# Will this change to a Trainium2 kernel pass its check?

The kernel runs 3 model parts in a row (fnetb, mingru, cerebras) on the 8 cores of one Trainium2 chip. It is written with Tile and Bass and kept as a source tree under src/, which a build step joins into one file. The check builds it, runs it in the instruction-level simulator with the race detector on, and compares the outputs with a reference. The source before the change passes.

## The change

~~~diff
--- a/src/common/blocks.py
+++ /dev/null
@@ -1,5 +0,0 @@
-RANKS = 8
-FIRST = 2
-def of(rank):
-    return (rank + RANKS - FIRST) % RANKS
-
--- a/src/common/exchange.py
+++ b/src/common/exchange.py
@@ -1,6 +1,5 @@
 from concourse.libnrt import PhysicalAddress
 from concourse.replica_groups import get_dma_mask_from_physical, logical_to_physical_core_id
-from src.common import blocks
 from src.common.tick import Tick, wait
 ARMS = 128
 def route(arm, rank):
@@ -60,16 +59,16 @@
         to = by(arm, rank)
         self.core.POOL.remote_dma(theirs, mine, arrived.sem, self.read.sem, **to)
         return engines(to)
-    def fan_out(self, arrived, theirs, mine, await_=(), calm=False):
+    def fan_out(self, arrived, theirs, mine, await_=()):
         G, transfer = self.core.POOL, self.transfer
         def send(arm, rank):
-            return sum(transfer(arm, r, arrived, theirs, mine(r), share_out) for r in range(8)) if rank == blocks.FIRST else 0
+            return sum(transfer(arm, r, arrived, theirs, mine(r), share_out) for r in range(8)) if rank == 0 else 0
         def landed(rank):
-            if calm and rank == blocks.FIRST:
-                G.nop().then_inc(self.calm.sem, 1)
             for tick in await_:
                 G.wait_ge(tick.sem, 8)
         return self.arms(send, landed if await_ else None)
+    def calm_down(self):
+        self.arms(lambda arm, rank: 0, lambda rank: self.core.POOL.nop().then_inc(self.calm.sem, 1) if rank else None)
     def to_root(self, i, theirs, mine):
         G, arrived = self.core.POOL, self.root[i]
         send = lambda arm, rank: self.transfer(arm, 0, arrived, theirs(rank), mine)
@@ -82,10 +81,10 @@
         send = lambda arm, rank: self.transfer(arm, rank ^ 1, self.hello, t[:, 8:16], t[:, 0:8])
         def landed(rank):
             c.POOL.wait_ge(self.hello.sem, 16)
-            if rank != blocks.FIRST:
+            if rank == 0:
                 c.POOL.nop().then_inc(self.calm.sem, 1)
         self.arms(send, landed)
-        c.marks["rows"] = (self.calm, self.calm.arrives(1))
+        c.marks["calm"] = (self.calm, self.calm.arrives(1))
         c.holds(c.dve, t)
         c.holds(c.pool, t)
 
--- a/src/fnetb/tables.py
+++ b/src/fnetb/tables.py
@@ -1,5 +1,4 @@
 from concourse import bass
-from src.common import blocks
 from src.common.tick import wait
 def load(core):
     c, mem, ins = core, core.mem, core.ins
@@ -10,8 +9,8 @@
         at = slice(512 * i, 512 * i + 512)
         for j, (name, eng) in enumerate((("cos_t", c.SP), ("sin_t", c.ACT))):
             half = pids[eng] % 2
-            for slot, rank in ((0, pids[eng]), (1, pids[eng] + 1 - half * 2)):
-                source = ins[f"fnetb_{name}"][bass.ds(blocks.of(rank) * 128, 128), at]
+            for slot, first in ((0, half * 128), (1, (1 - half) * 128)):
+                source = ins[f"fnetb_{name}"][bass.ds(first, 128), at]
                 c.table[i].by(eng.dma_start(out=mem[name][:, slot, at], in_=source), 16)
             n = 2 * i + j
             k = slice(2 * n, 2 * n + 2)
@@ -20,7 +19,7 @@
         c.holds(c.table[i], *c.names("cos_t", "sin_t"))
 def load_rows(core):
     c, x_rows = core, core.mem["x_rows"]
-    c.table[6].by(c.SP.dma_start(out=x_rows[:], in_=c.ins["fnetb_x"][bass.ds(blocks.of(c.rank_on_sp) * 128, 128), :]), 16)
+    c.table[6].by(c.SP.dma_start(out=x_rows[:], in_=c.ins["fnetb_x"][bass.ds(c.rank_on_sp * 128, 128), :]), 16)
     c.holds(c.table[6], x_rows)
 def spread_rows(core):
     c, mem = core, core.mem
--- a/src/main.py
+++ b/src/main.py
@@ -3,7 +3,7 @@
 GROUP, PAIR = ("core_a", "core_b"), "hbm"
 def input_shard_spec():
     return {
-        "fnetb_cos_d": (PAIR, None), "fnetb_sin_d": (PAIR, None),
+        "fnetb_cos_t": (GROUP, None), "fnetb_sin_t": (GROUP, None), "fnetb_cos_d": (PAIR, None), "fnetb_sin_d": (PAIR, None),
         "fnetb_w_m0up": (None, PAIR), "fnetb_b_m0up": (PAIR,), "fnetb_w_m0down": (PAIR, None),
         "mingru_w_y": (None, PAIR), "mingru_w_u": (None, PAIR), "mingru_w_f": (None, PAIR), "mingru_b_u": (PAIR,),
         "mingru_b_f": (PAIR,), "mingru_w_o": (PAIR, None), "mingru_w_mgate": (None, PAIR), "mingru_w_mup": (None, PAIR),
--- a/src/mingru/carry.py
+++ b/src/mingru/carry.py
@@ -1,9 +1,6 @@
 from concourse import bass, mybir
-from src.common import blocks
-from src.common.blocks import FIRST
 from src.common.tick import wait
 A = mybir.AluOpType
-assert FIRST == 2
 def in_order(core, tile, width):
     half = core.rank % 2
     flat = tile[:].rearrange("p s c -> p (s c)")
@@ -34,13 +31,13 @@
     c, mem, bank = core, core.mem, core.bank[0]
     wait(c.PE, c.dve, c.cleared)
     wait(c.PE, *c.links.ends.now)
-    for r in range(FIRST, 8):
+    for r in range(6):
         ins = c.PE.transpose(bank[:, 12 * r : 12 * r + 12], mem["steps_t"][:, r, :], mem["ident32"][0:12, 0:12])
     c.holds(c.pe, mem["steps_t"], mem["ident32"], bank)
     return c.pe.by(ins)
 def combine(core, received):
     c, V, out, joined = core, core.DVE, core.mem["carries"], core.mem["joined"]
-    steps = c.bank[0][:, 12 * FIRST : 96].rearrange("p (g h k) -> p h k g", g=3, h=2)
+    steps = c.bank[0][:, 0:72].rearrange("p (g h k) -> p h k g", g=3, h=2)
     wait(V, c.pe, received)
     for k in (0, 1):
         to = joined[:, k, :].rearrange("p (h f g) -> p h f g", h=2, g=4)[:, :, :, 1:4]
@@ -48,7 +45,7 @@
     wait(V, c.dve, v)
     v = c.dve.by(V.tensor_tensor_scan(out[:], joined[:, 1, :], joined[:, 0, :], 0.0, op0=A.mult, op1=A.add))
     wait(V, c.dve, v)
-    entering = out[:, bass.ds(c.rank % 2 * 24 + blocks.of(c.rank) // 2, 6, step=4)]
+    entering = out[:, bass.ds(c.rank % 2 * 24 + c.rank // 2, 6, step=4)]
     first, second = in_order(c, c.mem["carry"], 6)
     ends, _ = in_order(c, c.mem["last"], 12)
     V.tensor_copy(first, entering)
--- a/src/plan.py
+++ b/src/plan.py
@@ -25,6 +25,6 @@
     first, y, o = [*up, *down, *keys(0, 2), *gates[:1]], sides[:3], sides[3:]
     rows = [*tables, *early_rows, lambda: load_rows(core), *(row for pair in zip(first, small) for row in pair), *first[len(small) :]]
     rows += [*gates[1:], *keys(2, 4), *y, *o, *keys(4, 7), *gated[:2], *early(0, 2), *keys(7, 10), *gated[2:], *gated_down, *early(2, 8)]
-    rows += [*keys(10, 16), *later(8, 13), *heads[:5], ("rows",), *heads[5:], *later(13, 16), *dense]
+    rows += [*keys(10, 16), *later(8, 13), *heads, *later(13, 16), *dense[:-4], ("calm",), *dense[-4:]]
     core.stream.list(rows)
 
--- a/src/schedule.py
+++ b/src/schedule.py
@@ -2,7 +2,7 @@
 from src import plan
 from src.cerebras import config as cerebras, dense, finish as last, heads, intake, mix, out as output, prepare, scores, weights, widen
 from src.cerebras.keys import BANKS, Keys
-from src.common import blocks, consts, norm, sums
+from src.common import consts, norm, sums
 from src.common.arena import BF
 from src.common.core import Core
 from src.common.flip import flip
@@ -25,7 +25,7 @@
         attention(c, hand_over(c))
         dense_part(c)
     stores = [(outs[i][256 * n : 256 * n + 256, :], part[:, :]) for i, parts in enumerate(c.parts) for n, part in enumerate(parts)]
-    for some in (stores[:1], stores[1:3], stores[3:], [(outs[2][:, :], c.last[:, :])]):
+    for some in (stores[:1], stores[1:7], stores[7:], [(outs[2][:, :], c.last[:, :])]):
         store(c, some)
 def store(c, pairs):
     for arm in c.tc.SwitchCoreId([mybir.EngineType.SP], n=128):
@@ -33,7 +33,7 @@
             for out, source in pairs:
                 c.SP.dma_start(out=out, in_=source, max_dma_last_dim=1536)
 def send_rows(c, i):
-    c.links.to_root(i, lambda r: c.parts[i][blocks.of(r) // 2][128 * (r % 2) : 128 * (r % 2) + 128, :], c.mem["keep"][:])
+    c.links.to_root(i, lambda r: c.parts[i][r // 2][128 * (r % 2) : 128 * (r % 2) + 128, :], c.mem["keep"][:])
     c.holds(c.pool, c.mem["keep"], *c.parts[i])
 def fnet_layer(c):
     consts.load(c)
@@ -133,7 +133,7 @@
     counted = norm.stats(c, [keep[:, 0:384], keep[:, 384:768]], cerebras.EPS, True, [(c.act, a), (c.dve, d)])
     wait(c.POOL, c.dve, counted)
     stat = c.mem["stat"][:, 0:4]
-    v = c.links.fan_out(c.links.stats, c.mem["stat_in"][:, 0:4], lambda r: of(stat, r), (c.links.rows, c.links.stats), calm=True)
+    v = c.links.fan_out(c.links.stats, c.mem["stat_in"][:, 0:4], lambda r: of(stat, r), (c.links.rows, c.links.stats))
     c.sliced = c.links.fan_out(c.links.slices, c.mem["x_slice"][:], lambda r: keep[:, 192 * (r % 4) : 192 * (r % 4) + 192], (c.links.slices,))
     c.holds(c.pool, *c.names("keep", "row_in", "x_slice", "stat", "stat_in"))
     c.holds(c.dve, keep)
@@ -163,15 +163,17 @@
     mixed = mix.cached(c, ready)
     preload(c, F.Gelu_apprx_tanh)
     mix.exchange(c, mixed)
-    c.holds(c.pool, *c.parts[0][1:3])
+    c.holds(c.pool, c.parts[0][0])
 def dense_part(c):
     output.exchange(c, output.project(c))
-    c.holds(c.pool, c.parts[0][3], *c.parts[1])
+    c.holds(c.pool, *c.parts[0][1:], *c.parts[1][:3])
+    c.links.calm_down()
     c.stream.pump()
     warm(c, 90)
     ready = widen.flip(c, widen.normalize(c))
     warm(c, 20)
     dense.up(c, ready)
+    c.holds(c.pool, c.parts[1][3])
     warm(c, 24)
     last.finish(c, dense.down(c), c.last)
 
~~~

## Review

The change drops src/common/blocks.py and the rotation by FIRST, moves the calm increment from rank FIRST to a new calm_down, and renames the stream mark. How does src/common/exchange.py define arms, transfer, fan_out and calm, and which counts await them?

~~~text
$ cat -n src/common/exchange.py | sed -n '1,80p'
1	from concourse.libnrt import PhysicalAddress
2	from concourse.replica_groups import get_dma_mask_from_physical, logical_to_physical_core_id
3	from src.common import blocks
4	from src.common.tick import Tick, wait
5	ARMS = 128
6	def route(arm, rank):
7	    there = PhysicalAddress.from_phys(logical_to_physical_core_id(arm.logical - arm.logical % 8 + rank))
8	    return dict(pid=there.pnc, routing_id=there.rid, dma_engine_mask=get_dma_mask_from_physical(arm.pa.phys, there.phys))
9	def engines(to):
10	    return bin(to["dma_engine_mask"]).count("1")
11	def share_out(arm, rank):
12	    to, narrow = route(arm, rank), min(route(arm, r)["dma_engine_mask"] for r in range(8))
13	    if to["dma_engine_mask"] != narrow:
14	        to["dma_engine_mask"] &= ~narrow
15	    assert engines(to) == 8, to
16	    return to
17	class Links:
18	    def __init__(self, core):
19	        tick = lambda name: Tick(core.tc, name, fresh=True)
20	        self.core = core
21	        self.sent, self.lent, self.cast, self.read = (tick(n) for n in ("sent", "lent", "cast", "read"))
22	        self.pair, self.shared = ([tick(f"{n}{e}") for e in range(4)] for n in ("pair", "shared"))
23	        self.ends, self.mix, self.x = (tick(n) for n in ("ends_in", "mix_in", "x_in"))
24	        self.hidden = [tick(f"hidden_in{n}") for n in range(4)]
25	        self.rows, self.stats, self.slices = (tick(n) for n in ("rows_in", "stats_in", "slices_in"))
26	        self.calm = tick("calm")
27	        self.hello = tick("hello")
28	        self.root = [tick(f"root{i}") for i in range(3)]
29	        self.reads = dict.fromkeys(range(8), 0)
30	        self.waited = dict.fromkeys(range(8), 0)
31	    def to_pair(self, arrived, read, theirs, mine):
32	        c = self.core
33	        for arm in c.POOL.switch_core_id(n=ARMS):
34	            c.POOL.remote_dma(theirs, mine, arrived.sem, read.sem, **route(arm, arm.logical % 8 ^ 1))
35	        arrived.arrives(16)
36	        read.arrives(16)
37	        return c.pool.by(c.POOL.nop())
38	    def gather(self, arrived, theirs, mine, settle=True):
39	        c, G = self.core, self.core.POOL
40	        G.remote_dma_broadcast_einops(theirs, mine, arrived.sem, self.cast.sem, repeat="R p f -> S p R f")
41	        self.cast.arrives(G.remote_dma_broadcast_local_sem_inc)
42	        arrived.arrives(16)
43	        if settle:
44	            wait(G, *self.cast.now)
45	        c.pool.by(G.nop())
46	    def arms(self, send, landed=None):
47	        c, after = self.core, dict(self.reads)
48	        for arm in c.POOL.switch_core_id(n=ARMS):
49	            rank = arm.logical % 8
50	            after[rank] = self.reads[rank] + send(arm, rank)
51	            if landed:
52	                if after[rank] > self.waited[rank]:
53	                    c.POOL.wait_ge(self.read.sem, after[rank])
54	                landed(rank)
55	        self.reads = after
56	        if landed:
57	            self.waited = dict(after)
58	        return c.pool.by(c.POOL.nop())
59	    def transfer(self, arm, rank, arrived, theirs, mine, by=route):
60	        to = by(arm, rank)
61	        self.core.POOL.remote_dma(theirs, mine, arrived.sem, self.read.sem, **to)
62	        return engines(to)
63	    def fan_out(self, arrived, theirs, mine, await_=(), calm=False):
64	        G, transfer = self.core.POOL, self.transfer
65	        def send(arm, rank):
66	            return sum(transfer(arm, r, arrived, theirs, mine(r), share_out) for r in range(8)) if rank == blocks.FIRST else 0
67	        def landed(rank):
68	            if calm and rank == blocks.FIRST:
69	                G.nop().then_inc(self.calm.sem, 1)
70	            for tick in await_:
71	                G.wait_ge(tick.sem, 8)
72	        return self.arms(send, landed if await_ else None)
73	    def to_root(self, i, theirs, mine):
74	        G, arrived = self.core.POOL, self.root[i]
75	        send = lambda arm, rank: self.transfer(arm, 0, arrived, theirs(rank), mine)
76	        return self.arms(send, lambda rank: G.wait_ge(arrived.sem, 96) if rank == 0 else None)
77	    def greet(self, after):
78	        c, t = self.core, self.core.mem["hello"]
79	        v = c.dve.by(c.DVE.memset(t[:, 0:8], 0.0))
80	        wait(c.POOL, c.dve, v)
~~~

Calm was incremented in fan_out by rank FIRST after its reads, and by the diff's context in greet by the other ranks; new code reverses this. How does src/schedule.py order attention, dense_part and the stores, and where does greet stand?

~~~text
$ cat -n src/schedule.py | sed -n '1,80p'
1	from concourse import mybir
2	from src import plan
3	from src.cerebras import config as cerebras, dense, finish as last, heads, intake, mix, out as output, prepare, scores, weights, widen
4	from src.cerebras.keys import BANKS, Keys
5	from src.common import blocks, consts, norm, sums
6	from src.common.arena import BF
7	from src.common.core import Core
8	from src.common.flip import flip
9	from src.common.ready import preload, spare, warm
10	from src.common.tick import wait, waits
11	from src.fnetb import angles, columns, config as fnetb, down, finish, tables, tokens, up
12	from src.mingru import carry, config as mingru, gates, out, scan, sides, trail, up as gated
13	F = mybir.ActivationFunctionType
14	def run(tc, ins, outs):
15	    c = Core(tc, ins, outs)
16	    plan.place(c)
17	    plan.stream(c)
18	    c.turned, c.keys, c.pairs, c.scanned = [], Keys(c), 0, [0, 0]
19	    c.parts = [[c.nc.dram_tensor(f"gather{i}{n}", [256, 768], BF) for n in range(4)] for i in (0, 1)]
20	    c.last = c.nc.dram_tensor("gather2", [128, 1536], BF)
21	    with c.section("all layers"):
22	        fnet_layer(c)
23	        gates_part(c)
24	        gated_part(c)
25	        attention(c, hand_over(c))
26	        dense_part(c)
27	    stores = [(outs[i][256 * n : 256 * n + 256, :], part[:, :]) for i, parts in enumerate(c.parts) for n, part in enumerate(parts)]
28	    for some in (stores[:1], stores[1:3], stores[3:], [(outs[2][:, :], c.last[:, :])]):
29	        store(c, some)
30	def store(c, pairs):
31	    for arm in c.tc.SwitchCoreId([mybir.EngineType.SP], n=128):
32	        if arm.logical % 8 == 0:
33	            for out, source in pairs:
34	                c.SP.dma_start(out=out, in_=source, max_dma_last_dim=1536)
35	def send_rows(c, i):
36	    c.links.to_root(i, lambda r: c.parts[i][blocks.of(r) // 2][128 * (r % 2) : 128 * (r % 2) + 128, :], c.mem["keep"][:])
37	    c.holds(c.pool, c.mem["keep"], *c.parts[i])
38	def fnet_layer(c):
39	    consts.load(c)
40	    tables.load(c)
41	    c.stream.pump()
42	    consts.build(c)
43	    c.rank = c.DVE.partition_id()
44	    warm(c, 36)
45	    c.links.greet(c.table[1].now)
46	    spare(c)
47	    angles.turn(c, 0)
48	    angles.turn(c, 1)
49	    for k in range(8):
50	        if k + 2 < 8:
51	            angles.turn(c, k + 2)
52	        tokens.add(c, k)
53	    ready = tokens.evacuate(c)
54	    sums.send(c, 0, columns.product(c, 1, ready))
55	    columns.product(c, 0, ready)
56	    c.columns.build(0)
57	    preload(c, F.Gelu_apprx_tanh)
58	    summed = sums.receive(c, 0)
59	    c.stream.pump()
60	    xt = c.mem["xt0"]
61	    ready = turn_over(c, 0, summed, fnetb.EPS, True, xt, fnetb.GAIN, fnetb.BIAS, idle=16)
62	    hid = up.up(c, xt, ready, lambda: (tables.spread_rows(c), prepare.build(c)))
63	    c.stream.pump()
64	    sums.send(c, 1, down.product(c, 1, xt, hid[1]))
65	    c.columns.build(1)
66	    gates.biases(c)
67	    down.product(c, 0, xt, hid[0])
68	def turn_over(c, e, ready, eps, centred, xt, gain, bias=None, keep=None, idle=0):
69	    pieces = norm.halves(c)
70	    v = norm.stats(c, pieces, eps, centred, ready, keep)
71	    warm(c, idle)
72	    if centred:
73	        d, a = norm.scale(c, pieces, centred, v)
74	        flipped = flip(c, xt, [(c.dve, d), (c.act, a)], c.mem["rows"], c.mem["ident"], gain, bias)
75	    else:
76	        flipped = flip(c, xt, [(c.dve, norm.diagonal(c, v)), (c.act, c.kept)], keep, c.mem["diag"], gain)
77	    warm(c, 12)
78	    return sums.share(c, e, xt, flipped)
79	def gates_part(c):
80	    mem = c.mem
~~~

The diff moves the mark in the stream list from rows in the heads to calm before the last four dense rows. How does src/plan.py build the rows, and what does the mark split?

~~~text
$ cat -n src/plan.py | sed -n '1,40p'
1	from src.cerebras import config as cerebras_config
2	from src.cerebras import plan as cerebras
3	from src.common import columns, consts, shared
4	from src.fnetb import config as fnetb_config
5	from src.fnetb import plan as fnetb
6	from src.fnetb.tables import load_rows
7	from src.mingru import config as mingru_config
8	from src.mingru import plan as mingru
9	def place(core):
10	    for table in (consts.PLAN, columns.PLAN, shared.PLAN, fnetb.TENSORS, mingru.TENSORS, cerebras.TENSORS):
11	        core.mem.plan(table)
12	    core.columns.list(core.early, fnetb_config.COLUMNS)
13	    core.columns.list(core.small, mingru_config.COLUMNS + cerebras_config.COLUMNS)
14	def stream(core):
15	    ins, values = core.ins, core.mem["values"]
16	    keys = lambda first, last: cerebras.keys(ins, first, last)
17	    early = lambda a, b: cerebras.values(ins, values, a, b, "values, first half")
18	    later = lambda a, b: cerebras.values(ins, values, a, b, "values, second half")
19	    first = (("gain_row", "fnetb_g_b0"), ("bias_row", "fnetb_b_b0"), ("down_bias", "fnetb_b_m0down"))
20	    last = (("out_bias", "mingru_b_o"), ("v_bias", "cerebras_b_v"), ("o_bias", "cerebras_b_o"), ("end_bias", "cerebras_b_down"))
21	    early_rows = core.columns.loads(0) + [lambda v=v: consts.put(core, core.early, *v) for v in first]
22	    small = core.columns.loads(1) + [lambda v=v: consts.put(core, core.late, *v) for v in last]
23	    tables, up, down, gates, sides = fnetb.tables(ins), fnetb.up(ins), fnetb.down(ins), mingru.gates(ins), mingru.sides(ins)
24	    gated, gated_down, heads, dense = mingru.up(ins), mingru.down(ins), cerebras.heads(ins), cerebras.dense(ins)
25	    first, y, o = [*up, *down, *keys(0, 2), *gates[:1]], sides[:3], sides[3:]
26	    rows = [*tables, *early_rows, lambda: load_rows(core), *(row for pair in zip(first, small) for row in pair), *first[len(small) :]]
27	    rows += [*gates[1:], *keys(2, 4), *y, *o, *keys(4, 7), *gated[:2], *early(0, 2), *keys(7, 10), *gated[2:], *gated_down, *early(2, 8)]
28	    rows += [*keys(10, 16), *later(8, 13), *heads[:5], ("rows",), *heads[5:], *later(13, 16), *dense]
29	    core.stream.list(rows)
~~~

The mark is renamed from rows to calm, and blocks is deleted. Where does src/ read marks, blocks, FIRST, rank_on_sp or calm?

~~~text
$ grep -rnE 'marks|blocks|FIRST|rank_on_sp|calm|"rows"' src
src/schedule.py:5:from src.common import blocks, consts, norm, sums
src/schedule.py:36:    c.links.to_root(i, lambda r: c.parts[i][blocks.of(r) // 2][128 * (r % 2) : 128 * (r % 2) + 128, :], c.mem["keep"][:])
src/schedule.py:74:        flipped = flip(c, xt, [(c.dve, d), (c.act, a)], c.mem["rows"], c.mem["ident"], gain, bias)
src/schedule.py:136:    v = c.links.fan_out(c.links.stats, c.mem["stat_in"][:, 0:4], lambda r: of(stat, r), (c.links.rows, c.links.stats), calm=True)
src/common/norm.py:53:    c, st, rows = core, core.mem["stat" + of], core.mem["rows" + of]
src/common/core.py:23:        self.marks = {}
src/common/stream.py:53:            if row[0] in c.marks:
src/common/stream.py:54:                wait(c.SP, *c.marks[row[0]])
src/common/stream.py:55:            return row[0] in c.marks
src/common/shared.py:4:    "send": ("act", 12288, (128, 768), BF), "rows": ("act", 13824, (128, 768), BF), "keep": ("act", 15360, (128, 768), BF),
src/common/exchange.py:3:from src.common import blocks
src/common/exchange.py:26:        self.calm = tick("calm")
src/common/exchange.py:63:    def fan_out(self, arrived, theirs, mine, await_=(), calm=False):
src/common/exchange.py:66:            return sum(transfer(arm, r, arrived, theirs, mine(r), share_out) for r in range(8)) if rank == blocks.FIRST else 0
src/common/exchange.py:68:            if calm and rank == blocks.FIRST:
src/common/exchange.py:69:                G.nop().then_inc(self.calm.sem, 1)
src/common/exchange.py:85:            if rank != blocks.FIRST:
src/common/exchange.py:86:                c.POOL.nop().then_inc(self.calm.sem, 1)
src/common/exchange.py:88:        c.marks["rows"] = (self.calm, self.calm.arrives(1))
src/common/rsqrt.py:4:MAGIC, FIRST, SLOPE, SECOND = 1595908753.0, 1.68511826, -0.70798292, 1.5000003
src/common/rsqrt.py:13:    for z, constant in ((z1, FIRST), (z2, SECOND)):
src/common/blocks.py:2:FIRST = 2
src/common/blocks.py:4:    return (rank + RANKS - FIRST) % RANKS
src/fnetb/tables.py:2:from src.common import blocks
src/fnetb/tables.py:7:    c.rank_on_sp = pids[c.SP]
src/fnetb/tables.py:14:                source = ins[f"fnetb_{name}"][bass.ds(blocks.of(rank) * 128, 128), at]
src/fnetb/tables.py:23:    c.table[6].by(c.SP.dma_start(out=x_rows[:], in_=c.ins["fnetb_x"][bass.ds(blocks.of(c.rank_on_sp) * 128, 128), :]), 16)
src/fnetb/finish.py:26:        ins = c.ACT.activation(mem["rows"][:, at], mem["keep"][:, at], SQUARE, scale=768**-0.5, accum_out=total[:, h : h + 1])
src/fnetb/finish.py:31:    c.holds(c.act, *c.names("rows", "square_sums", "keep"))
src/plan.py:28:    rows += [*keys(10, 16), *later(8, 13), *heads[:5], ("rows",), *heads[5:], *later(13, 16), *dense]
src/mingru/carry.py:2:from src.common import blocks
src/mingru/carry.py:3:from src.common.blocks import FIRST
src/mingru/carry.py:6:assert FIRST == 2
src/mingru/carry.py:37:    for r in range(FIRST, 8):
src/mingru/carry.py:43:    steps = c.bank[0][:, 12 * FIRST : 96].rearrange("p (g h k) -> p h k g", g=3, h=2)
src/mingru/carry.py:51:    entering = out[:, bass.ds(c.rank % 2 * 24 + blocks.of(c.rank) // 2, 6, step=4)]
~~~

The stream module waits on SP at lines 53 to 55 for a marked row. How does pump treat the mark, and where does it stop?

~~~text
$ cat -n src/common/stream.py | sed -n '1,80p'
1	from src.common.arena import REGION
2	from src.common.tick import Tick, wait, waits
3	UNIT, UNITS, DEPTH = 1536, REGION["ring"][1] // 1536, 6
4	RUN = 1536
5	PART = 2048
6	def cut(out, source):
7	    shape = out.shape
8	    n, d = (1, shape[1]) if len(shape) == 2 else shape[1:]
9	    run = RUN if 2 * d > RUN else None
10	    if len(shape) == 2:
11	        k = -(-2 * d // PART)
12	        return [(out[:, i * d // k : (i + 1) * d // k], source[:, i * d // k : (i + 1) * d // k], run) for i in range(k)]
13	    if run:
14	        return [(out[:, i, :], source[:, i, :], run) for i in range(n)]
15	    step = -(-n // -(-2 * n * d // PART))
16	    return [(out[:, i : min(i + step, n), :], source[:, i : min(i + step, n), :], None) for i in range(0, n, step)]
17	class Load:
18	    def __init__(self, name, source, shape, units, at):
19	        self.name, self.source, self.shape, self.units, self.at = name, source, shape, units, at
20	        self.tensor, self.landed, self.freed = None, [], None
21	class Stream:
22	    def __init__(self, core):
23	        self.core, self.ticks = core, [Tick(core.tc, f"load{i}") for i in range(DEPTH)]
24	        self.rows, self.loads, self.by_name, self.next, self.head, self.issued = [], [], {}, 0, 0, 0
25	        self.flown, self.depth = [], DEPTH
26	        self.placed = []
27	    def list(self, rows):
28	        for row in rows:
29	            if callable(row) or len(row) != 4:
30	                self.rows.append(row)
31	                continue
32	            name, source, shape, units = row
33	            if self.head % UNITS + units > UNITS:
34	                self.head += UNITS - self.head % UNITS
35	            load = Load(name, source, shape, units, self.head)
36	            self.head += units
37	            self.rows.append(load)
38	            self.loads.append(load)
39	            self.by_name[name] = load
40	    def limit(self, depth):
41	        return lambda: setattr(self, "depth", depth)
42	    def pump(self):
43	        while self.next < len(self.rows) and self.write(self.rows[self.next]):
44	            self.next += 1
45	    def write(self, row):
46	        c = self.core
47	        if isinstance(row, Load):
48	            return self.ring_load(row)
49	        if callable(row):
50	            row()
51	            return True
52	        if len(row) == 1:
53	            if row[0] in c.marks:
54	                wait(c.SP, *c.marks[row[0]])
55	            return row[0] in c.marks
56	        if row[4] not in c.free:
57	            return False
58	        self.placed += self.fly(row[3], row[1], row[2], c.free[row[4]])
59	        return True
60	    def fly(self, out, source, tensor, free):
61	        c, raised = self.core, []
62	        for to, piece, run in cut(out, source):
63	            tick = self.ticks[len(self.flown) % DEPTH]
64	            if len(self.flown) >= self.depth:
65	                wait(c.SP, *self.flown[-self.depth])
66	            waits(c.SP, free)
67	            self.flown.append((tick, tick.by(c.SP.dma_start(out=to, in_=piece, max_dma_last_dim=run), 16)))
68	            raised.append(self.flown[-1])
69	            c.holds(tick, tensor)
70	        return raised
71	    def ring_load(self, load):
72	        c, i = self.core, self.issued
73	        over = [x for x in self.loads[:i] if x.at < load.at + load.units - UNITS and x.at + x.units > load.at - UNITS]
74	        if any(x.freed is None for x in over):
75	            return False
76	        load.tensor = c.mem.place(load.name, "ring", load.at % UNITS * UNIT, load.shape)
77	        load.landed = self.fly(load.tensor[:], load.source, load.tensor, [(c.pe, max(x.freed for x in over))] if over else [])
78	        self.issued += 1
79	        return True
80	    def use(self, *names):
~~~

The diff makes fnetb_cos_t and fnetb_sin_t sharded by GROUP in src/main.py. What are GROUP, PAIR and the shard spec?

~~~text
$ cat -n src/main.py | sed -n '1,50p'
1	from src.schedule import run
2	ALL = ("core_a", "core_b", "hbm")
3	GROUP, PAIR = ("core_a", "core_b"), "hbm"
4	def input_shard_spec():
5	    return {
6	        "fnetb_cos_d": (PAIR, None), "fnetb_sin_d": (PAIR, None),
7	        "fnetb_w_m0up": (None, PAIR), "fnetb_b_m0up": (PAIR,), "fnetb_w_m0down": (PAIR, None),
8	        "mingru_w_y": (None, PAIR), "mingru_w_u": (None, PAIR), "mingru_w_f": (None, PAIR), "mingru_b_u": (PAIR,),
9	        "mingru_b_f": (PAIR,), "mingru_w_o": (PAIR, None), "mingru_w_mgate": (None, PAIR), "mingru_w_mup": (None, PAIR),
10	        "mingru_w_mdown": (PAIR, None),
11	        "cerebras_w_q": (None, GROUP), "cerebras_w_k": (None, GROUP), "cerebras_w_v": (None, GROUP), "cerebras_b_q": (GROUP,),
12	        "cerebras_b_k": (GROUP,), "cerebras_b_v": (GROUP,), "cerebras_k_past": (PAIR, GROUP, None, None),
13	        "cerebras_v_past": (PAIR, GROUP, None, None), "cerebras_w_o": (None, ALL), "cerebras_b_o": (ALL,),
14	        "cerebras_w_up": (None, ALL), "cerebras_b_up": (ALL,), "cerebras_w_down": (None, ALL), "cerebras_b_down": (ALL,),
15	    }
16	def tile_stack_fnetb_mingru_cerebras_kernel(tc, ins, outs):
17	    run(tc, ins, outs)
~~~

The diff replaces blocks.of offsets in the table loads by half offsets inside a shard. What does pids hold, how is half used and what does the rest of tables.py do?

~~~text
$ cat -n src/fnetb/tables.py | sed -n '1,45p'
1	from concourse import bass
2	from src.common import blocks
3	from src.common.tick import wait
4	def load(core):
5	    c, mem, ins = core, core.mem, core.ins
6	    pids = {c.SP: c.SP.partition_id(), c.ACT: c.ACT.partition_id()}
7	    c.rank_on_sp = pids[c.SP]
8	    x = ins["fnetb_x"].rearrange("(c p) d -> p c d", p=128)
9	    for i in (0, 1):
10	        at = slice(512 * i, 512 * i + 512)
11	        for j, (name, eng) in enumerate((("cos_t", c.SP), ("sin_t", c.ACT))):
12	            half = pids[eng] % 2
13	            for slot, rank in ((0, pids[eng]), (1, pids[eng] + 1 - half * 2)):
14	                source = ins[f"fnetb_{name}"][bass.ds(blocks.of(rank) * 128, 128), at]
15	                c.table[i].by(eng.dma_start(out=mem[name][:, slot, at], in_=source), 16)
16	            n = 2 * i + j
17	            k = slice(2 * n, 2 * n + 2)
18	            c.table[2 + n].by(eng.dma_start(out=mem["x_cols"][:, k, :], in_=x[:, k, bass.ds(half * 384, 384)]), 16)
19	            c.holds(c.table[2 + n], mem["x_cols"])
20	        c.holds(c.table[i], *c.names("cos_t", "sin_t"))
21	def load_rows(core):
22	    c, x_rows = core, core.mem["x_rows"]
23	    c.table[6].by(c.SP.dma_start(out=x_rows[:], in_=c.ins["fnetb_x"][bass.ds(blocks.of(c.rank_on_sp) * 128, 128), :]), 16)
24	    c.holds(c.table[6], x_rows)
25	def spread_rows(core):
26	    c, mem = core, core.mem
27	    wait(c.PE, *c.early.now)
28	    for i, name in enumerate(("gain", "bias")):
29	        for h in (0, 1):
30	            bank, at = c.bank[2 * i + h], slice(384 * h, 384 * h + 384)
31	            v = c.pe.by(c.PE.matmul(bank[:, 0:384], lhsT=mem["ones"][:], rhs=mem[f"{name}_row"][:, at], start=True, stop=True))
32	            wait(c.DVE, c.pe, v)
33	            c.dve.by(c.DVE.tensor_copy(mem[f"{name}_rows"][:, at], bank[:, 0:384]))
34	            c.holds(c.dve, bank)
35	    c.holds(c.pe, *c.names("ones", "gain_row", "bias_row"), *c.bank[0:4])
36	    c.holds(c.dve, *c.names("gain_rows", "bias_rows"))
37	    c.spread = c.dve.now
~~~

The diff changes which ranks are transposed and which columns combine reads. How do join, exchange, receive and combine in carry.py order the ranks and cover bank 0?

~~~text
$ cat -n src/mingru/carry.py | sed -n '1,70p'
1	from concourse import bass, mybir
2	from src.common import blocks
3	from src.common.blocks import FIRST
4	from src.common.tick import wait
5	A = mybir.AluOpType
6	assert FIRST == 2
7	def in_order(core, tile, width):
8	    half = core.rank % 2
9	    flat = tile[:].rearrange("p s c -> p (s c)")
10	    return flat[:, bass.ds(half * width, width)], flat[:, bass.ds((1 - half) * width, width)]
11	def join(core, v):
12	    c, V, step = core, core.DVE, core.mem["step"]
13	    first, second = in_order(c, c.mem["last"], 12)
14	    two = lambda ap: ap.rearrange("p (k f) -> p k f", k=2)
15	    wait(V, c.dve, v)
16	    v = c.dve.by(V.tensor_tensor(two(step[:]), two(first), second[:, 6:12].unsqueeze(1).broadcast_to([128, 2, 6]), op=A.mult))
17	    wait(V, c.dve, v)
18	    v = c.dve.by(V.tensor_tensor(step[:, 0:6], step[:, 0:6], second[:, 0:6], op=A.add))
19	    c.holds(c.dve, step, c.mem["last"])
20	    return v
21	def exchange(core, v):
22	    c, mem, bank = core, core.mem, core.bank[0]
23	    wait(c.PE, c.dve, v)
24	    w = c.pe.by(c.PE.transpose(bank[0:12, 0:128], mem["step"][:], mem["ident32"][:]))
25	    wait(c.DVE, c.pe, w)
26	    v = c.dve.by(c.DVE.tensor_copy(mem["step_t"][:], bank[0:12, 0:128]))
27	    c.cleared = c.dve.by(c.DVE.memset(mem["joined"][:], 0.0))
28	    wait(c.POOL, c.dve, v)
29	    c.links.gather(c.links.ends, mem["steps_t"][:], mem["step_t"][:])
30	    c.holds(c.pe, *c.names("step", "ident32"), bank)
31	    c.holds(c.dve, mem["step_t"])
32	    c.holds(c.pool, mem["step_t"])
33	def receive(core):
34	    c, mem, bank = core, core.mem, core.bank[0]
35	    wait(c.PE, c.dve, c.cleared)
36	    wait(c.PE, *c.links.ends.now)
37	    for r in range(FIRST, 8):
38	        ins = c.PE.transpose(bank[:, 12 * r : 12 * r + 12], mem["steps_t"][:, r, :], mem["ident32"][0:12, 0:12])
39	    c.holds(c.pe, mem["steps_t"], mem["ident32"], bank)
40	    return c.pe.by(ins)
41	def combine(core, received):
42	    c, V, out, joined = core, core.DVE, core.mem["carries"], core.mem["joined"]
43	    steps = c.bank[0][:, 12 * FIRST : 96].rearrange("p (g h k) -> p h k g", g=3, h=2)
44	    wait(V, c.pe, received)
45	    for k in (0, 1):
46	        to = joined[:, k, :].rearrange("p (h f g) -> p h f g", h=2, g=4)[:, :, :, 1:4]
47	        v = c.dve.by(V.tensor_copy(to, steps[:, :, 6 * k : 6 * k + 6]))
48	    wait(V, c.dve, v)
49	    v = c.dve.by(V.tensor_tensor_scan(out[:], joined[:, 1, :], joined[:, 0, :], 0.0, op0=A.mult, op1=A.add))
50	    wait(V, c.dve, v)
51	    entering = out[:, bass.ds(c.rank % 2 * 24 + blocks.of(c.rank) // 2, 6, step=4)]
52	    first, second = in_order(c, c.mem["carry"], 6)
53	    ends, _ = in_order(c, c.mem["last"], 12)
54	    V.tensor_copy(first, entering)
55	    v = c.dve.by(V.tensor_tensor(second, entering, ends[:, 6:12], op=A.mult))
56	    wait(V, c.dve, v)
57	    v = c.dve.by(V.tensor_tensor(second, second, ends[:, 0:6], op=A.add))
58	    c.holds(c.dve, out, joined, *c.names("carry", "last"), c.bank[0])
59	    return v
~~~

The first eighty lines of src/schedule.py showed send_rows and the stores. What are the remaining attention and dense_part lines, where the diff places calm_down and the holds?

~~~text
$ cat -n src/schedule.py | sed -n '158,185p'
158	    d, a, spread = weights.rows(c, scored, new)
159	    v = heads.value(c)
160	    waits(c.PE, {tick.name: (tick, n) for tick, n in c.stream.placed}.values())
161	    ready = weights.columns(c, d, a)
162	    mix.new(c, spread, v)
163	    mixed = mix.cached(c, ready)
164	    preload(c, F.Gelu_apprx_tanh)
165	    mix.exchange(c, mixed)
166	    c.holds(c.pool, *c.parts[0][1:3])
167	def dense_part(c):
168	    output.exchange(c, output.project(c))
169	    c.holds(c.pool, c.parts[0][3], *c.parts[1])
170	    c.stream.pump()
171	    warm(c, 90)
172	    ready = widen.flip(c, widen.normalize(c))
173	    warm(c, 20)
174	    dense.up(c, ready)
175	    warm(c, 24)
176	    last.finish(c, dense.down(c), c.last)
~~~

Open hazards: block order hard-coded elsewhere; register bounds once the modulo by 8 is gone; the table shard's row order; the eight-engine assertion for rank 0; SP stalling on calm; loads no longer behind calm. Where does src/cerebras read a rank or send to root?

~~~text
$ grep -rnE 'rank|to_root|fan_out|c\.SP|gather\(|sliced|parts' src/cerebras
src/cerebras/mix.py:26:    c.links.gather(c.links.mix, mem["all_mix"][:], mem["mix_t"][:])
src/cerebras/dense.py:24:        c.links.gather(c.links.hidden[n], theirs[:], mine, settle=n == 3)
src/cerebras/finish.py:9:    c.links.to_root(2, lambda r: gather[:, 192 * r : 192 * r + 192], mem["y_own"][:])
src/cerebras/out.py:7:    wait(c.PE, c.pool, c.sliced)
src/cerebras/out.py:28:    c.links.gather(c.links.x, mem["all_x"][:], x[:])
~~~

src/plan.py takes heads and dense from src/cerebras/plan.py. Which tensors form the last four dense rows that stand behind calm?

~~~text
$ cat -n src/cerebras/plan.py | sed -n '1,50p'
1	from src.common.arena import BF, F32
2	TENSORS = {
3	    "v_bias": ("const", 5440, (1, 384), BF), "o_bias": ("const", 6208, (1, 192), BF), "ones32": ("const", 6592, (128, 1), F32),
4	    "quarter": ("const", 6624, (128, 192), BF),
5	    "flipped_keys": ("keys", 0, (128, 192, 128), BF), "values": ("values", 0, (128, 48, 512), BF),
6	    "row_in": ("act", 16896, (64, 768), BF), "rows_in": ("act", 23040, (64, 768), BF), "stat_in": ("act", 39584, (64, 8), F32),
7	    "all_mix": ("act", 26112, (128, 8, 192), BF),
8	    "all_x": ("act", 18432, (128, 8, 102), F32), "x_sent": ("act", 29600, (128, 102), F32), "h_t": ("act", 3072, (128, 12, 64), BF), "q_t": ("act", 4608, (128, 192), BF),
9	    "k_t": ("act", 4992, (128, 192), BF), "qk": ("act", 5376, (128, 192), F32), "new_v": ("act", 36608, (64, 384), BF),
10	    "spread": ("act", 37376, (64, 3, 64), BF), "scores": ("act", 0, (128, 192), F32), "weights": ("act", 768, (64, 384), BF),
11	    "fourfold": ("act", 23040, (64, 3, 4, 128), BF), "weights_t": ("act", 34656, (128, 4, 192), BF), "mix_t": ("act", 36192, (128, 192), BF),
12	    "x_own": ("act", 37760, (128, 192), F32), "end_bias": ("act", 30368, (1, 192), BF),
13	    "x_slice": ("act", 30752, (128, 192), BF), "peak": ("act", 31136, (64, 16), F32), "y_own": ("act", 31200, (128, 192), BF),
14	    "wide_rows": ("act", 31584, (128, 1536), BF), "h2_t": ("act", 0, (128, 12, 128), BF), "hidden3": ("act", 3072, (128, 6, 128), BF),
15	    "all_hidden0": ("act", 6144, (128, 8, 128), BF), "all_hidden1": ("act", 8192, (128, 8, 256), BF),
16	    "all_hidden2": ("act", 12288, (128, 8, 256), BF), "all_hidden3": ("act", 16384, (128, 8, 128), BF),
17	}
18	def by_fours(source):
19	    return source.rearrange("b h s e -> (b h s e)").rearrange("(q p x) -> p q x", p=128, x=512)
20	def keys(ins, first, last):
21	    source = by_fours(ins["cerebras_k_past"])
22	    return [(f"key{i}", source[:, 3 * i : 3 * i + 3, :], (128, 3, 512), 2) for i in range(first, last)]
23	def values(ins, tensor, first, last, key):
24	    source = by_fours(ins["cerebras_v_past"])
25	    return [(f"value{i}", source[:, 3 * i : 3 * i + 3, :], tensor, tensor[:, 3 * i : 3 * i + 3, :], key) for i in range(first, last)]
26	def heads(ins):
27	    fours = lambda name: ins[name].rearrange("(k c p) d -> k p c d", p=128, c=4)
28	    return [(f"c{n}{k}", fours(f"cerebras_w_{n}")[k], (128, 4, 384), 2) for n in "qkv" for k in range(3)]
29	def dense(ins):
30	    up = ins["cerebras_w_up"].rearrange("(k c p) d -> k p c d", p=128, c=2)
31	    down = ins["cerebras_w_down"].rearrange("(k c p) d -> k p c d", p=128, c=8)
32	    rows = [("co", ins["cerebras_w_o"].rearrange("(c p) d -> p c d", p=128), (128, 12, 192), 3)]
33	    return rows + [(f"cu{k}", up[k], (128, 2, 768), 2) for k in range(6)] + [(f"cd{k}", down[k], (128, 8, 192), 2) for k in range(6)]
~~~

The plan shows cd2 to cd5 alone standing behind calm, in the ring. The order of POOL and PE in the last part is open: whether output.project or its exchange needs a row behind calm. Where does src/cerebras use the stream rows by name?

~~~text
$ grep -rnE 'stream|pump|\"c[oud]|f\"c|c\.free|wait\(c\.(POOL|SP)' src/cerebras
src/cerebras/mix.py:25:    wait(c.POOL, c.dve, mixed)
src/cerebras/intake.py:29:        c.holds(tick, mem["h_t"], c.bank[h], mem["cols"])
src/cerebras/widen.py:35:        c.holds(tick, mem["h2_t"], mem["cols"], c.bank[j])
src/cerebras/plan.py:3:    "v_bias": ("const", 5440, (1, 384), BF), "o_bias": ("const", 6208, (1, 192), BF), "ones32": ("const", 6592, (128, 1), F32),
src/cerebras/plan.py:4:    "quarter": ("const", 6624, (128, 192), BF),
src/cerebras/plan.py:28:    return [(f"c{n}{k}", fours(f"cerebras_w_{n}")[k], (128, 4, 384), 2) for n in "qkv" for k in range(3)]
src/cerebras/plan.py:32:    rows = [("co", ins["cerebras_w_o"].rearrange("(c p) d -> p c d", p=128), (128, 12, 192), 3)]
src/cerebras/plan.py:33:    return rows + [(f"cu{k}", up[k], (128, 2, 768), 2) for k in range(6)] + [(f"cd{k}", down[k], (128, 8, 192), 2) for k in range(6)]
src/cerebras/dense.py:9:    w = c.stream.use(*(f"cu{k}" for k in range(6)))
src/cerebras/dense.py:21:        wait(c.POOL, c.act, c.act.by(ins))
src/cerebras/dense.py:26:    c.stream.free(*(f"cu{k}" for k in range(6)))
src/cerebras/dense.py:28:    c.holds(c.act, mem["hidden3"], mem["cols"])
src/cerebras/dense.py:31:    w = c.stream.use(*(f"cd{k}" for k in range(6)))
src/cerebras/dense.py:41:    c.stream.free(*(f"cd{k}" for k in range(6)))
src/cerebras/finish.py:8:    wait(c.POOL, c.dve, v)
src/cerebras/heads.py:13:        w = c.stream.use(*(f"c{n}{k}" for k in range(3)))
src/cerebras/heads.py:19:        c.stream.free(*(f"c{n}{k}" for k in range(3)))
src/cerebras/heads.py:29:    c.holds(c.act, mem["q_t"], mem["cols"], c.bank[2])
src/cerebras/heads.py:30:    c.holds(c.dve, mem["k_t"], mem["cols"], c.bank[3])
src/cerebras/heads.py:34:    w = c.stream.use(*(f"cv{k}" for k in range(3)))
src/cerebras/heads.py:40:    c.stream.free(*(f"cv{k}" for k in range(3)))
src/cerebras/out.py:6:    w = c.stream.use("co")
src/cerebras/out.py:17:    c.stream.free("co")
src/cerebras/out.py:27:    wait(c.POOL, c.dve, v)
src/cerebras/keys.py:12:            w, at = c.stream.use(f"key{i}"), 4 + self.n % 4
src/cerebras/keys.py:18:            c.holds(c.pe, bank, c.mem["ident"], c.stream.by_name[f"key{i}"].tensor)
src/cerebras/keys.py:20:                c.stream.free(f"key{i}")
~~~

out.py line 6 uses co and dense.py line 31 the cd rows. No printed line showed the table's mesh or its full shape. The range of partition_id stays open, as do the engine masks of rank 0 and the other holders of bank 0. The question for the check is whether any of these stops the changed kernel.

## Verdict

1. The change makes rank r own block r, shards the tables by GROUP, makes rank 0 the fan_out sender, and moves calm and the stores' holds.
2. Carry: ranks 2 to 7 held blocks 0 to 5; now ranks 0 to 5 do. receive fills columns 0 to 71 of bank 0 and combine reads those, ordered by c.pe; carry.py line 35 waits for the step_t copy through c.cleared. Closed there; other users of bank 0 were not all printed.
3. Tables: finish.py line 9 puts rank r at column 192r, so GROUP likely numbers r // 2; half * 128 then selects block r. The full table shape was not seen.
4. Calm: greet, which follows the first pump (schedule.py lines 41 and 45), formerly raised it on seven ranks; SP waits at the mark on every rank, but on those seven greet alone satisfied the wait. Now greet raises it once on rank 0 and calm_down once elsewhere: no second increment reaches the wait.
5. Deadlock: cd2 to cd5 stand behind calm. out.py uses co, dense.up uses cu; cd is first used at dense.py line 31, after calm_down. The stores follow on SP. Closed.
6. Stores: to_root waits for 96 on rank 0 before the pool tick; the new holds are later pool ticks. Closed against a race.
7. Open: share_out's eight-engine assertion for rank 0 and the upper bound of partition_id without the modulo. Both likely hold. A pass weighs most.

Forecast: passes.

## The check

~~~text
tile_stack_fnetb_mingru_cerebras.py: 50 modules, 1673 lines
Relative error of output 0 in the simulator: 3.646e-03
Relative error of output 1 in the simulator: 6.453e-03
Relative error of output 2 in the simulator: 7.492e-03
1 passed
~~~

## What the pass rests on

The run passed, so the bounds, masks and table shape left open did not stop it. The place of calm behind co likely decides whether calm_down can be reached. Do lines of out.py make POOL's exchange depend on co?

~~~text
$ cat -n src/cerebras/out.py | sed -n '1,32p'
1	from src.common.arena import BF
2	from src.common.ready import warm
3	from src.common.tick import wait
4	def project(core):
5	    c, mem, out = core, core.mem, core.bank[0][:, 0:192]
6	    w = c.stream.use("co")
7	    wait(c.PE, c.pool, c.sliced)
8	    c.PE.matmul(out, lhsT=mem["ident"][:], rhs=mem["x_slice"][:], start=True, stop=False)
9	    c.PE.matmul(out, lhsT=mem["ones"][:], rhs=mem["o_bias"][:], start=False, stop=False)
10	    warm(c, 30)
11	    wait(c.PE, *c.links.mix.now)
12	    for head in range(12):
13	        g, i = divmod(head, 3)
14	        lhsT = mem["all_mix"][:, 2 * g : 2 * g + 2, :].rearrange("p r (b h) -> p h (r b)", h=3)[:, i]
15	        ins = c.PE.matmul(out, lhsT=lhsT, rhs=w[:, head, :], start=False, stop=head == 11)
16	    v = c.pe.by(ins)
17	    c.stream.free("co")
18	    c.holds(c.pe, *c.names("ident", "x_slice", "ones", "o_bias", "all_mix"), c.bank[0])
19	    return v
20	def exchange(core, summed):
21	    c, mem, x = core, core.mem, core.mem["x_sent"]
22	    out = c.bank[0][:, 0:192]
23	    wait(c.DVE, c.pe, summed)
24	    c.DVE.tensor_copy(x[:, 0:96].bitcast(BF), out)
25	    v = c.dve.by(c.DVE.bn_stats(x[:, 96:102], out))
26	    c.dve.by(c.DVE.tensor_copy(mem["x_own"][:], out))
27	    wait(c.POOL, c.dve, v)
28	    c.links.gather(c.links.x, mem["all_x"][:], x[:])
29	    c.holds(c.dve, x, mem["x_own"], c.bank[0])
30	    c.holds(c.pool, x, mem["all_x"])
~~~

Does stream.use make PE wait for a landed load, and what does it assert of a load not yet issued?

~~~text
$ cat -n src/common/stream.py | sed -n '71,98p'
71	    def ring_load(self, load):
72	        c, i = self.core, self.issued
73	        over = [x for x in self.loads[:i] if x.at < load.at + load.units - UNITS and x.at + x.units > load.at - UNITS]
74	        if any(x.freed is None for x in over):
75	            return False
76	        load.tensor = c.mem.place(load.name, "ring", load.at % UNITS * UNIT, load.shape)
77	        load.landed = self.fly(load.tensor[:], load.source, load.tensor, [(c.pe, max(x.freed for x in over))] if over else [])
78	        self.issued += 1
79	        return True
80	    def use(self, *names):
81	        loads, last = [self.by_name[name] for name in names], {}
82	        for load in loads:
83	            assert load.tensor is not None, f"{load.name} has not been issued: its place is still taken"
84	            for tick, n in load.landed:
85	                last[tick.name] = max(last.get(tick.name, (tick, 0)), (tick, n), key=lambda pair: pair[1])
86	        waits(self.core.PE, last.values())
87	        return [load.tensor for load in loads] if len(names) > 1 else loads[0].tensor
88	    def free(self, *names):
89	        for name in names:
90	            load = self.by_name[name]
91	            load.freed = self.core.pe.n
92	            self.core.holds(self.core.pe, load.tensor)
~~~

What is the exact text of the changed rows in src/plan.py, and which rows stand before and behind the calm mark?

~~~text
$ cat -n src/plan.py | sed -n '23,30p'
23	    tables, up, down, gates, sides = fnetb.tables(ins), fnetb.up(ins), fnetb.down(ins), mingru.gates(ins), mingru.sides(ins)
24	    gated, gated_down, heads, dense = mingru.up(ins), mingru.down(ins), cerebras.heads(ins), cerebras.dense(ins)
25	    first, y, o = [*up, *down, *keys(0, 2), *gates[:1]], sides[:3], sides[3:]
26	    rows = [*tables, *early_rows, lambda: load_rows(core), *(row for pair in zip(first, small) for row in pair), *first[len(small) :]]
27	    rows += [*gates[1:], *keys(2, 4), *y, *o, *keys(4, 7), *gated[:2], *early(0, 2), *keys(7, 10), *gated[2:], *gated_down, *early(2, 8)]
28	    rows += [*keys(10, 16), *later(8, 13), *heads, *later(13, 16), *dense[:-4], ("calm",), *dense[-4:]]
29	    core.stream.list(rows)
~~~

Out.py shows POOL's gather at line 28 waiting for DVE, DVE for PE, and PE for co through stream.use; line 28 of src/plan.py places calm behind co. What does the check report when calm stands in front of co?

The place of the calm mark in src/plan.py line 28 should guard against a cycle. SP waits for calm, which ranks 1 to 7 raise in calm_down only after output.exchange on POOL. That exchange waits for DVE, DVE for PE, and PE for the load of co. With the mark in front of dense, co stands behind the wait on SP. On ranks 1 to 7 SP, PE, DVE and POOL should then wait in a circle, and the run should stop with a deadlock that names semaphores.

~~~diff
--- a/src/plan.py
+++ b/src/plan.py
@@ -25,6 +25,6 @@
     first, y, o = [*up, *down, *keys(0, 2), *gates[:1]], sides[:3], sides[3:]
     rows = [*tables, *early_rows, lambda: load_rows(core), *(row for pair in zip(first, small) for row in pair), *first[len(small) :]]
     rows += [*gates[1:], *keys(2, 4), *y, *o, *keys(4, 7), *gated[:2], *early(0, 2), *keys(7, 10), *gated[2:], *gated_down, *early(2, 8)]
-    rows += [*keys(10, 16), *later(8, 13), *heads, *later(13, 16), *dense[:-4], ("calm",), *dense[-4:]]
+    rows += [*keys(10, 16), *later(8, 13), *heads, *later(13, 16), ("calm",), *dense]
     core.stream.list(rows)
 
~~~

It should be a deadlock of the run, not of the build: the message likely names semaphores.

~~~text
tile_stack_fnetb_mingru_cerebras.py: 50 modules, 1673 lines
E   concourse.bass_interp.DeadlockException: Deadlock detected!
Core 0 deadlocked waiting for Sem136 (x_in), sem=2 is_ge 16 in I-7945
Core 0 deadlocked waiting for Sem102 (act), sem=99 is_ge 103 in I-8026:  PL RemoteDMABroadcastHostgenTriggerAnt wait:S[act]>=103 out=[dt.bfloat16@timed_kernel/all_hidden0_175_set:[[1024, 128], [1, 1024]]] in=[dt.bfloat16@timed_kernel/hidden3_174_set:[[768, 128], [1, 128]]] contiguous_bytes=256 remote_sem=137 remote_sem_name=hidden_in0 local_sem_update=SyncUpdate(sync_type='semaphore', id=124, ant_name='cast', update_mode='sem-add-imm', update_value=16, update_reg=None) src_strid
Core 0 deadlocked waiting for Sem136 (x_in), sem=2 is_ge 16 in I-7928: DVE BNStatsAggregate wait:S[x_in]>=16 out=[dt.float32@timed_kernel/stat_111_set:[[8, 128], [1, 2]]] in=[dt.float32@timed_kernel/all_x_154_set+96:[[816, 128], [102, 8], [1, 6]]]  update:S[dve]++1 layer=timed_kernel
Core 0 deadlocked waiting for Sem103 (dve), sem=179 is_ge 188 in I-7952:  PE Matmult wait:S[dve]>=188 out=[dt.float32@bank0_set:[[512, 128], [1, 128]]] in=[dt.bfloat16@timed_kernel/ident_95_set:[[128, 128], [1, 128]], dt.bfloat16@timed_kernel/wide_rows_172_set:[[1536, 128], [1, 128]]] start_tensor_calc=True stop_tensor_S[load2]+=16 layer=timed_kernel
Core 0 deadlocked waiting for Sem104 (pool), sem=17 is_ge 21 in I-11012:  SP EventSemaphore wait:S[pe]>=18 wait:S[pool]>=21  layer=timed_kernel
(cores stuck: [0, 1, 2, 3, 4, 5, 6, 7]; every core's waits and its program are in check.log)
1 failed
~~~

## Why

In the changed kernel, SP waits for calm in front of the last four dense rows, cd2 to cd5. greet raises calm on rank 0, calm_down on the other ranks after output.exchange. That exchange needs co, which stands ahead of the mark in src/plan.py; dense.down uses the cd rows later. The changed kernel passed. With the mark moved in front of co, the run deadlocked: core 0 stood at x_in with 2 of 16, and all eight cores were stuck. This fits a circle through calm and co on ranks 1 to 7, but the printed waits are those of core 0 alone. The runs do not isolate the new block order, table shards or holds. In these runs, the kernel held where raising calm needed no load behind its mark, and deadlocked where it did.

Read before the verdict: src/common/exchange.py:1-80, src/schedule.py:1-80, src/plan.py:1-40, src/common/stream.py:1-80, src/main.py:1-50, src/fnetb/tables.py:1-45, src/mingru/carry.py:1-70, src/schedule.py:158-185, src/cerebras/plan.py:1-50.
